# Will this change to a Trainium2 kernel pass its check?

The kernel runs 3 model parts in a row (ast, sdxl, stablelm) on the 8 cores of one Trainium2 chip. It is written with Tile and Bass and kept as a source tree under src/, which a build step joins into one file. The check builds it, runs it in the instruction-level simulator with the race detector on, and compares the outputs with a reference. The source before the change passes.

## The change

~~~diff
--- a/src/ast/attention.py
+++ b/src/ast/attention.py
@@ -9,9 +9,9 @@
 from src.common.shapes import CORES, PART, even_pieces
 from src.common.units import Attention, Unit
 def follow(env, i, cols):
-    columns = Gathered(env, f"a{i}.1", cfg.COLS)
+    columns = Gathered(env, f"a{i}.1", cfg.COLS, cfg.GATHER_WAVES)
     at = i * cfg.COLS
-    return Follow(env, env.tile("a.x")[:], env.tile(f"a{i}.n1")[:], "work0", cfg.EPS, columns.mine, columns.half, lambda k: cols.col("g_a", at + k), lambda k: cols.col("b_a", at + k))
+    return Follow(env, env.tile("a.x")[:], env.tile(f"a{i}.n1")[:], "work0", cfg.EPS, columns.mine, columns.size, lambda k: cols.col("g_a", at + k), lambda k: cols.col("b_a", at + k))
 def first(env, cols):
     ahead, x = follow(env, 0, cols), env.tile("a.x")
     with Section(env, "a0_norm") as s:
@@ -21,16 +21,16 @@
             ahead.added(at, size, s.do("dve", env.nc.vector.tensor_copy, x[:, here], env.tile("a.xin")[:, here]))
         ahead.end()
 def gather(env, i):
-    Gathered(env, f"a{i}.1", cfg.COLS).send()
+    Gathered(env, f"a{i}.1", cfg.COLS, cfg.GATHER_WAVES).send()
 def attend(env, i, cols):
-    source, weight = Gathered(env, f"a{i}.1", cfg.COLS), env.tile(f"a{i}.wqkv")
+    source, weight = Gathered(env, f"a{i}.1", cfg.COLS, cfg.GATHER_WAVES), env.tile(f"a{i}.wqkv")
     outs = [env.tile(f"a{i}.mu{u}") for u in range(3)]
     with Section(env, f"a{i}_attention") as s:
         banks = Banks(env)
         s.warm(banks.flat(3), cfg.WARM)
         made, columns = {}, [slice(j * PART, (j + 1) * PART) for j in range(3)]
         jobs = [Job(weight, columns[j], bank, lambda token, j=j: made.update({j: token})) for j, bank in enumerate((4, 6, 2))]
-        products.run(s, banks, source.group, jobs, products.halves(cfg.COLS), begun=env.stream.signal)
+        products.run(s, banks, source.group, jobs, source.rounds(), begun=env.stream.signal)
         keys = [qkv.key(s, banks, 4, part, slot, made[0], cols.col("b_k", i, part)) for slot, part in enumerate((LOW, HIGH))]
         queries = [qkv.query(s, banks, 6, part, unit, half, made[1], cols.col("b_q", i, part)) for unit, part, half in ((0, LOW, 0), (1, LOW, 1), (2, HIGH, None))]
         banks.release(4, 2, *keys)
@@ -38,8 +38,8 @@
         units = [Unit(u, slot, outs[u], (queries[u],), (keys[slot],), ()) for u, slot in enumerate((0, 0, 1))]
         work = Attention(s, banks, units)
         work.ahead(0, 0)
-        ready = qkv.value(s, banks, 2, PART, slice(0, 2), made[2], env.tile("vt0"), 7, cols.col("b_v", i))
-        work.ahead(0, 1, 2)
+        ready = qkv.value(s, banks, 2, PART, slice(0, 2), made[2], env.tile("vt0"), (6, 7), cols.col("b_v", i), lambda: work.ahead(0, 1))
+        work.ahead(0, 2)
         for unit in units:
             unit.ready_v = ready
         work.run()
--- a/src/ast/config.py
+++ b/src/ast/config.py
@@ -5,6 +5,7 @@
 WHOLE = 1
 HIDDEN = 3072 // CORES // PART
 WARM, WARM_UP, WARM_OUT, WARM_NORM, WARM_SUM = 18, 24, 6, 10, 8
+GATHER_WAVES = 3
 EPS = "eps5"
 PAIR, ALL = ("core_a", "core_b"), ("core_a", "core_b", "hbm")
 SHARDING = {
--- a/src/ast/mlp.py
+++ b/src/ast/mlp.py
@@ -9,13 +9,13 @@
 from src.common.shapes import PART
 from src.common.shares import Shares
 def follow(env, i, cols):
-    columns = Gathered(env, f"a{i}.2", cfg.COLS)
+    columns = Gathered(env, f"a{i}.2", cfg.COLS, cfg.GATHER_WAVES)
     at = i * cfg.COLS
-    return Follow(env, env.tile("a.x")[:], env.tile(f"a{i}.n2")[:], "work1", cfg.EPS, columns.mine, columns.half, lambda k: cols.col("g_m", at + k), lambda k: cols.col("b_m", at + k))
+    return Follow(env, env.tile("a.x")[:], env.tile(f"a{i}.n2")[:], "work1", cfg.EPS, columns.mine, columns.size, lambda k: cols.col("g_m", at + k), lambda k: cols.col("b_m", at + k))
 def gather(env, i):
-    Gathered(env, f"a{i}.2", cfg.COLS).send()
+    Gathered(env, f"a{i}.2", cfg.COLS, cfg.GATHER_WAVES).send()
 def forward(env, i, cols):
-    source, shares = Gathered(env, f"a{i}.2", cfg.COLS), Shares(env, f"a{i}", WAVES)
+    source, shares = Gathered(env, f"a{i}.2", cfg.COLS, cfg.GATHER_WAVES), Shares(env, f"a{i}", WAVES)
     weight = env.tile(f"a{i}.wup")
     with Section(env, f"a{i}_mlp") as s:
         banks = Banks(env)
--- a/src/ast/plan.py
+++ b/src/ast/plan.py
@@ -5,7 +5,7 @@
 from src.common.shapes import BF16, CORES, F32, HEAD, PART, SHARD
 FIRST_COLUMNS = cfg.LAYERS * 2 * cfg.COLS
 COLUMNS = cfg.LAYERS * (2 * cfg.COLS + 3 + cfg.HIDDEN)
-WAVES = (3, 3)
+WAVES = (3, 2, 1)
 def layer(i):
     a = f"a{i}"
     before, early = (("setup", "setup"), ("a0.sum", "a0.mnorm"))[i]
@@ -17,12 +17,12 @@
         Buffer(f"{a}.wup", [PART, cfg.COLS, cfg.HIDDEN * PART], BF16, mlp, f"{a}.up"),
         Buffer(f"{a}.wdown", [PART, cfg.HIDDEN, cfg.WIDTH], BF16, mlp, f"{a}.up"),
         Buffer(f"{a}.n1", [SHARD, cfg.WIDTH], BF16, before, f"{a}.norm"),
-        *gathered.buffers(f"{a}.1", cfg.COLS, SHARD, before, f"{a}.qkv", early),
+        *gathered.buffers(f"{a}.1", cfg.COLS, cfg.GATHER_WAVES, SHARD, before, f"{a}.qkv", early),
         *(Buffer(f"{a}.mu{u}", [HEAD, CORES, HALF], BF16, f"{a}.qkv", f"{a}.out") for u in range(2 * cfg.WHOLE + 1)),
         Buffer(f"{a}.mf", [HEAD, CORES, 2, HALF], BF16, f"{a}.qkv", f"{a}.out"),
         Buffer(f"{a}.ms", [HEAD, CORES, HALF], BF16, f"{a}.qkv", f"{a}.out"),
         Buffer(f"{a}.n2", [SHARD, cfg.WIDTH], BF16, f"{a}.out", f"{a}.mnorm"),
-        *gathered.buffers(f"{a}.2", cfg.COLS, SHARD, f"{a}.out", f"{a}.up", f"{a}.qkv"),
+        *gathered.buffers(f"{a}.2", cfg.COLS, cfg.GATHER_WAVES, SHARD, f"{a}.out", f"{a}.up", f"{a}.qkv"),
         Buffer(f"{a}.hid", [PART, cfg.HIDDEN, CORES * SHARD], BF16, f"{a}.up", f"{a}.up"),
         *shares.buffers(a, WAVES, f"{a}.mnorm", f"{a}.sum"),
     ]
--- a/src/common/follow.py
+++ b/src/common/follow.py
@@ -2,9 +2,9 @@
 from src.common.shapes import PART
 BANKS = ((4, 5), (6, 7))
 class Follow:
-    def __init__(self, env, x, normed, work, eps, columns, half, gain, bias, pick=slice(None)):
+    def __init__(self, env, x, normed, work, eps, columns, wave, gain, bias, pick=slice(None)):
         self.env, self.x, self.normed, self.work, self.eps = env, x, normed, work, eps
-        self.columns, self.half, self.gain, self.bias, self.pick = columns, half, gain, bias, pick
+        self.columns, self.wave, self.gain, self.bias, self.pick = columns, wave, gain, bias, pick
         self.rows, self.width = x.shape
     def begin(self, s, banks):
         self.s, self.norm = s, Norm(s, banks, self.env.tile(self.work), self.eps, self.rows)
@@ -15,10 +15,14 @@
     def end(self):
         self.norm.scale()
         blocks = self.normed.shape[1] // PART
-        halves = [range(at, min(at + self.half, blocks)) for at in range(0, blocks, self.half)]
-        applied = [self.apply(ks[0] * PART, (ks[-1] + 1) * PART) for ks in halves]
-        turned = [self.norm.turn(self.normed, ks, banks, needs) for ks, banks, needs in zip(halves, BANKS, applied)]
-        for ks, banks, (places, tokens) in zip(halves, BANKS, turned):
+        waves = [range(at, at + self.wave) for at in range(0, blocks, self.wave)]
+        applied = {}
+        for i, ks in enumerate(waves):
+            for j in (i, i + 1):
+                if j < len(waves) and j not in applied:
+                    applied[j] = self.apply(waves[j][0] * PART, (waves[j][-1] + 1) * PART)
+            banks = BANKS[i % 2]
+            places, tokens = self.norm.turn(self.normed, ks, banks, applied[i])
             self.norm.spread(ks, places, tokens, banks, self.columns, self.gain, self.bias, self.pick)
 class FollowRounded(Follow):
     def __init__(self, env, x, y, *rest, **more):
--- a/src/common/gathered.py
+++ b/src/common/gathered.py
@@ -1,28 +1,31 @@
 from src.common.arena import Buffer
 from src.common.shapes import BF16, CORES, PART
 GROUP = 4
-def buffers(tag, cols, sent, first, last, free):
-    half = [PART, cols // 2, sent]
+def buffers(tag, cols, waves, sent, first, last, free):
+    size = cols // waves
     return [
         b
-        for i in (0, 1)
+        for i in range(waves)
         for b in (
-            Buffer(f"{tag}.hs{i}", half, BF16, first, last),
-            Buffer(f"{tag}.h{i}", [PART, CORES, cols // 2, sent], BF16, free, last),
+            Buffer(f"{tag}.hs{i}", [PART, size, sent], BF16, first, last),
+            Buffer(f"{tag}.h{i}", [PART, CORES, size, sent], BF16, free, last),
         )
     ]
 class Gathered:
-    def __init__(self, env, tag, cols):
-        self.env, self.half = env, cols // 2
-        self.sent = [env.tile(f"{tag}.hs{i}") for i in (0, 1)]
-        self.every = [env.tile(f"{tag}.h{i}") for i in (0, 1)]
+    def __init__(self, env, tag, cols, waves):
+        self.env, self.size, self.waves = env, cols // waves, waves
+        assert self.size * waves == cols
+        self.sent = [env.tile(f"{tag}.hs{i}") for i in range(waves)]
+        self.every = [env.tile(f"{tag}.h{i}") for i in range(waves)]
     def mine(self, k):
-        return self.sent[k // self.half][:, k % self.half, :]
+        return self.sent[k // self.size][:, k % self.size, :]
     def send(self):
         flat = "p r k t -> p r (k t)", "p k t -> p (k t)"
         self.env.exchange.gather([(dst[:].rearrange(flat[0]), src[:].rearrange(flat[1])) for dst, src in zip(self.every, self.sent)])
+    def rounds(self):
+        return [range(at, at + self.size) for at in range(0, self.size * self.waves, self.size)]
     def tokens(self, k, cores, t=slice(None)):
-        return self.every[k // self.half][:, cores, k % self.half, t]
+        return self.every[k // self.size][:, cores, k % self.size, t]
     def group(self, k, i):
         return self.tokens(k, slice(i * GROUP, (i + 1) * GROUP))
 
--- a/src/common/mlp.py
+++ b/src/common/mlp.py
@@ -23,7 +23,7 @@
         return done
 def up(s, banks, source, depth, jobs):
     for first in range(0, len(jobs), len(PAIRS)):
-        rounds = [range(depth)] if first else products.halves(depth)
+        rounds = [range(depth)] if first else source.rounds()
         products.run(s, banks, source.group, jobs[first : first + len(PAIRS)], rounds, begun=None if first else s.env.stream.signal)
 def down(s, banks, hidden, weight, depth, shares, turn):
     env = s.env
--- a/src/common/products.py
+++ b/src/common/products.py
@@ -22,8 +22,6 @@
                     other()
             if last:
                 job.done(made)
-def halves(depth):
-    return [range(depth // 2), range(depth // 2, depth)]
 def pair(banks, bank, rows):
     return banks.view(bank, 2)[rows, :, :PIECE]
 def wide(ap):
--- a/src/common/qkv.py
+++ b/src/common/qkv.py
@@ -17,18 +17,19 @@
     if bias is None:
         return s.do("dve", env.nc.vector.tensor_scalar_mul, out, src, SCALE, needs=(made,))
     return s.do("dve", env.nc.vector.tensor_scalar, out=out, in0=src, scalar1=bias, scalar2=SCALE, op0=ALU.add, op1=ALU.mult, needs=(made,))
-def value(s, banks, bank, rows, slots, made, vt, spare, bias=None):
+def value(s, banks, bank, rows, slots, made, vt, spare, bias=None, between=lambda: None):
     env, half = s.env, TOKENS // PART // 2
     flat = evacuate(s, wide(vt[:rows, :]), pair(banks, bank, slice(0, rows)), bias, made)
     banks.release(bank, 2, flat)
-    out = banks.flat(spare)[:, : half * rows].rearrange("p (b n) -> p b n", n=rows)
+    between()
     tokens = []
-    for i in (0, 1):
+    for i, bank in enumerate(spare):
+        out = banks.flat(bank)[:, : half * rows].rearrange("p (b n) -> p b n", n=rows)
         for b in range(half):
             at = (i * half + b) * PART
-            turned = s.matmul(out[:, b, :], vt[:rows, at : at + PART], env.tile("ident")[:rows, :rows], needs=(flat, *banks.needs(spare)), mark=b == half - 1)
+            turned = s.matmul(out[:, b, :], vt[:rows, at : at + PART], env.tile("ident")[:rows, :rows], needs=(flat, *banks.needs(bank)), mark=b == half - 1)
         dst = env.tile("v")[:, i * half : (i + 1) * half, slots, :HEAD]
         tokens.append(s.do("act", env.nc.scalar.copy, dst, out.rearrange("p b (n e) -> p b n e", e=HEAD), needs=(turned,)))
-        banks.release(spare, 1, tokens[-1])
+        banks.release(bank, 1, tokens[-1])
     return tokens
 
--- a/src/common/rows.py
+++ b/src/common/rows.py
@@ -8,9 +8,10 @@
         follow.begin(s, banks)
         outs = [banks.flat(i)[:SHARD, :size] for i, (_, size) in enumerate(cuts)]
         s.warm(banks.flat(0), warm[0])
-        first = [(env.tile("ones")[:1, :SHARD], bias), *early]
         for out, (at, size) in zip(outs, cuts):
-            s.accumulate(out, [(lhs, rows[:, at : at + size]) for lhs, rows in first], stop=False, mark=False)
+            s.matmul(out, env.tile("ones")[:1, :SHARD], bias[:, at : at + size], stop=False)
+        for out, (at, size) in zip(outs, cuts):
+            s.accumulate(out, [(lhs, rows[:, at : at + size]) for lhs, rows in early], start=False, stop=False, mark=False)
         for out, (at, size) in zip(outs, cuts):
             made = s.accumulate(out, [(lhs, rows[:, at : at + size]) for lhs, rows in late], start=False)
             here = x[:, at : at + size]
--- a/src/common/section.py
+++ b/src/common/section.py
@@ -64,8 +64,8 @@
         for i, (lhs, rhs) in enumerate(pairs):
             token = self.matmul(out, lhs, rhs, start and i == 0, stop and i == last, needs if i == 0 else (), mark and i == last)
         return token
-    def warm(self, out, count):
+    def warm(self, out, count, needs=()):
         zeros = self.env.tile("zeros")
         for i in range(count):
-            self.matmul(out, zeros[:, : out.shape[0]], zeros[:, : out.shape[1]], mark=i == count - 1)
+            self.matmul(out, zeros[:, : out.shape[0]], zeros[:, : out.shape[1]], needs=needs, mark=i == count - 1)
 
--- a/src/common/units.py
+++ b/src/common/units.py
@@ -2,7 +2,7 @@
 from src.common.heads import HALF, UNIT
 from src.common.shapes import ACT, ALU, AXIS, BF16, F32, HEAD, PART, TOKENS
 BUFS = 2
-WARM = 8
+WARM = 4
 BLOCKS, CUTS = TOKENS // PART, UNIT // PART
 def buffers(first, last):
     return [
@@ -73,7 +73,7 @@
                 self.score(i, b)
     def run(self):
         n = len(self.units)
-        self.s.warm(self.banks.flat(6), WARM)
+        self.s.warm(self.banks.flat(5), WARM, self.banks.needs(5))
         self.turn(0)
         self.ahead(1, 0, 1)
         for i in range(n):
--- a/src/sdxl/attention.py
+++ b/src/sdxl/attention.py
@@ -10,12 +10,12 @@
 from src.sdxl import config as cfg, cross
 UNIT_SLOTS = (0, 0, 1, 1, 2)
 def follow(env, cols, before):
-    columns, (x, y) = Gathered(env, "s.1", cfg.COLS), before
-    return FollowRounded(env, x, y, env.tile("s.n1")[:], "work0", cfg.EPS, columns.mine, columns.half, lambda k: cols.col("g_a", k), lambda k: cols.col("b_a", k))
+    columns, (x, y) = Gathered(env, "s.1", cfg.COLS, cfg.GATHER_WAVES), before
+    return FollowRounded(env, x, y, env.tile("s.n1")[:], "work0", cfg.EPS, columns.mine, columns.size, lambda k: cols.col("g_a", k), lambda k: cols.col("b_a", k))
 def gather(env):
-    Gathered(env, "s.1", cfg.COLS).send()
+    Gathered(env, "s.1", cfg.COLS, cfg.GATHER_WAVES).send()
 def attend(env):
-    source, weight = Gathered(env, "s.1", cfg.COLS), env.tile("s.wqkv")
+    source, weight = Gathered(env, "s.1", cfg.COLS, cfg.GATHER_WAVES), env.tile("s.wqkv")
     outs = [env.tile(f"s.mu{u}") for u in range(len(UNIT_SLOTS))]
     with Section(env, "s_attention") as s:
         banks = Banks(env)
@@ -23,7 +23,7 @@
         made = {}
         def job(j, bank, rows=PART):
             return Job(weight, slice(j * PART, j * PART + rows), bank, lambda token: made.update({j: token}))
-        products.run(s, banks, source.group, [job(0, 4), job(1, 6), job(2, 2)], products.halves(cfg.COLS), begun=env.stream.signal)
+        products.run(s, banks, source.group, [job(0, 4), job(1, 6), job(2, 2)], source.rounds(), begun=env.stream.signal)
         keys = [qkv.key(s, banks, bank, part, slot, made[j]) for slot, (j, bank, part) in enumerate(((0, 4, LOW), (0, 4, HIGH), (2, 2, LOW)))]
         places = ((1, 6, LOW, 0), (1, 6, LOW, 1), (1, 6, HIGH, 0), (1, 6, HIGH, 1), (2, 2, HIGH, None))
         queries = [qkv.query(s, banks, bank, part, unit, half, made[j]) for unit, (j, bank, part, half) in enumerate(places)]
@@ -34,8 +34,8 @@
         work = Attention(s, banks, units)
         beside = iter([lambda b=b: work.ahead(0, b) for b in range(3)])
         products.run(s, banks, source.group, [job(4, 6, HEAD), job(3, 4)], [range(cfg.COLS)], beside=beside)
-        ready = qkv.value(s, banks, 6, HEAD, slice(2, 3), made[4], env.tile("vt1"), 7)
-        ready += qkv.value(s, banks, 4, PART, slice(0, 2), made[3], env.tile("vt0"), 7)
+        ready = qkv.value(s, banks, 6, HEAD, slice(2, 3), made[4], env.tile("vt1"), (7, 7))
+        ready += qkv.value(s, banks, 4, PART, slice(0, 2), made[3], env.tile("vt0"), (7, 7))
         for unit in units:
             unit.ready_v = ready
         work.run()
--- a/src/sdxl/config.py
+++ b/src/sdxl/config.py
@@ -7,6 +7,7 @@
 MINE = (WHOLE + 1) * HEAD
 HIDDEN = 5120 // CORES // PART
 WARM, WARM_UP, WARM_OUT, WARM_NORM, WARM_SUM = 18, 24, 6, 10, 8
+GATHER_WAVES = 5
 EPS = "eps5"
 PAIR, ALL = ("core_a", "core_b"), ("core_a", "core_b", "hbm")
 SHARDING = {
--- a/src/sdxl/mlp.py
+++ b/src/sdxl/mlp.py
@@ -9,12 +9,12 @@
 from src.sdxl import config as cfg
 from src.sdxl.plan import WAVES
 def follow(env, cols):
-    columns = Gathered(env, "s.2", cfg.COLS)
-    return Follow(env, env.tile("s.x")[:], env.tile("s.n2")[:], "work0", cfg.EPS, columns.mine, columns.half, lambda k: cols.col("g_m", k), lambda k: cols.col("b_m", k))
+    columns = Gathered(env, "s.2", cfg.COLS, cfg.GATHER_WAVES)
+    return Follow(env, env.tile("s.x")[:], env.tile("s.n2")[:], "work0", cfg.EPS, columns.mine, columns.size, lambda k: cols.col("g_m", k), lambda k: cols.col("b_m", k))
 def gather(env):
-    Gathered(env, "s.2", cfg.COLS).send()
+    Gathered(env, "s.2", cfg.COLS, cfg.GATHER_WAVES).send()
 def forward(env, cols):
-    source, shares = Gathered(env, "s.2", cfg.COLS), Shares(env, "s", WAVES)
+    source, shares = Gathered(env, "s.2", cfg.COLS, cfg.GATHER_WAVES), Shares(env, "s", WAVES)
     gate, lin = env.tile("s.wgate"), env.tile("s.wup")
     with Section(env, "s_mlp") as s:
         banks = Banks(env)
--- a/src/sdxl/plan.py
+++ b/src/sdxl/plan.py
@@ -4,7 +4,7 @@
 from src.common.shapes import BF16, CORES, F32, HEAD, PART, SHARD
 from src.sdxl import config as cfg
 COLUMNS = 6 * cfg.COLS + 2 * cfg.HIDDEN
-WAVES = (5, 5)
+WAVES = (4, 3, 2, 1)
 SLOTS = cfg.WHOLE + 1
 def memory():
     return [
@@ -19,7 +19,7 @@
 def cross():
     pairs = cfg.WIDTH // PART
     return [
-        Buffer("s.wcq", [PART, cfg.COLS, cfg.WIDTH], BF16, "s.qkv", "s.cross"),
+        Buffer("s.wcq", [PART, cfg.COLS, cfg.WIDTH], BF16, "a1.up", "s.cross"),
         Buffer("s.wco", [PART, cfg.COLS, cfg.WIDTH], BF16, "s.qkv", "s.cout"),
         Buffer("s.cn", [SHARD, cfg.WIDTH], BF16, "s.out", "s.cross"),
         Buffer("s.ch", [PART, cfg.COLS, SHARD], BF16, "s.out", "s.cross"),
@@ -38,21 +38,21 @@
         *cross(),
         Buffer("s.x", [SHARD, cfg.WIDTH], F32, "s.norm", "s.sum"),
         Buffer("s.wqkv", [PART, cfg.COLS, 3 * cfg.MINE], BF16, "a1.qkv", "s.qkv"),
-        Buffer("s.wof", [PART, CORES, cfg.WIDTH], BF16, "s.qkv", "s.out"),
-        Buffer("s.wos", [HEAD, CORES // 2, cfg.WIDTH], BF16, "s.qkv", "s.out"),
+        Buffer("s.wof", [PART, CORES, cfg.WIDTH], BF16, "a1.qkv", "s.out"),
+        Buffer("s.wos", [HEAD, CORES // 2, cfg.WIDTH], BF16, "a1.qkv", "s.out"),
         Buffer("s.wgate", [PART, cfg.COLS, cfg.HIDDEN * PART], BF16, "s.attn", "s.up"),
         Buffer("s.wup", [PART, cfg.COLS, cfg.HIDDEN * PART], BF16, "s.attn", "s.up"),
         Buffer("s.wdown", [PART, cfg.HIDDEN, cfg.WIDTH], BF16, "s.attn", "s.up"),
         Buffer("s.n1", [SHARD, cfg.WIDTH], BF16, "a1.sum", "s.norm"),
-        *gathered.buffers("s.1", cfg.COLS, SHARD, "a1.sum", "s.qkv", "a1.mnorm"),
+        *gathered.buffers("s.1", cfg.COLS, cfg.GATHER_WAVES, SHARD, "a1.sum", "s.qkv", "a1.mnorm"),
         *(Buffer(f"s.mu{u}", [HEAD, CORES, HALF], BF16, "s.qkv", "s.out") for u in range(2 * cfg.WHOLE + 1)),
         Buffer("s.mf", [PART, CORES, 2, HALF], BF16, "s.attn", "s.out"),
         Buffer("s.ms", [HEAD, CORES, HALF], BF16, "s.attn", "s.out"),
         Buffer("s.n2", [SHARD, cfg.WIDTH], BF16, "s.cout", "s.mnorm"),
-        *gathered.buffers("s.2", cfg.COLS, SHARD, "s.cout", "s.up", "s.cross"),
+        *gathered.buffers("s.2", cfg.COLS, cfg.GATHER_WAVES, SHARD, "s.cout", "s.up", "s.cross"),
         Buffer("s.hid", [PART, cfg.HIDDEN, CORES * SHARD], BF16, "s.up", "s.up"),
         *shares.buffers("s", WAVES, "s.mnorm", "s.sum"),
         Buffer("y1", [SHARD, cfg.WIDTH], BF16, "s.sum", "s.publish"),
-        Buffer("y1.all", [SHARD, CORES, cfg.WIDTH], BF16, "s.up", "l.out"),
+        Buffer("y1.all", [SHARD, CORES, cfg.WIDTH], BF16, "s.sum", "l.out"),
     ]
 
--- a/src/stablelm/attention.py
+++ b/src/stablelm/attention.py
@@ -8,18 +8,18 @@
 from src.stablelm.plan import EARLIEST, MEETINGS, ROWS
 from src.stablelm.project import BLOCKS, Projection
 def follow(env, cols, before):
-    columns, (x, y) = Gathered(env, "l", cfg.COLS), before
+    columns, (x, y) = Gathered(env, "l", cfg.COLS, cfg.GATHER_WAVES), before
     gain, bias = (lambda k: cols.col("g_a", k)), (lambda k: cols.col("b_a", k))
-    return FollowRounded(env, x, y, env.tile("l.n")[:], "work1", cfg.EPS, columns.mine, columns.half, gain, bias, slice(1, SHARD, 2))
+    return FollowRounded(env, x, y, env.tile("l.n")[:], "work1", cfg.EPS, columns.mine, columns.size, gain, bias, slice(1, SHARD, 2))
 def gather(env):
-    Gathered(env, "l", cfg.COLS).send()
+    Gathered(env, "l", cfg.COLS, cfg.GATHER_WAVES).send()
 def attend(env, cols):
     mixed = [env.tile(f"l.m{j}") for j in range(BLOCKS)]
     outs = [mixed[i // 2][i % 2 * HEAD : (i % 2 + 1) * HEAD, :] for i in range(cfg.HEADS)]
     with Section(env, "l_attention") as s:
         banks = Banks(env)
         s.warm(banks.flat(0), cfg.WARM)
-        work = Projection(s, banks, cols, Gathered(env, "l", cfg.COLS))
+        work = Projection(s, banks, cols, Gathered(env, "l", cfg.COLS, cfg.GATHER_WAVES))
         work.products()
         heads = Heads(s, banks, work.ready, outs)
         heads.run()
--- a/src/stablelm/config.py
+++ b/src/stablelm/config.py
@@ -7,6 +7,7 @@
 MINE = HEADS * HEAD
 TURNED = 16
 WARM = 16
+GATHER_WAVES = 4
 EPS = "eps6"
 ALL = ("core_a", "core_b", "hbm")
 SHARDING = {
--- a/src/stablelm/plan.py
+++ b/src/stablelm/plan.py
@@ -26,7 +26,7 @@
         *columns.buffers("l", COLUMNS, "l.vectors", "l.vectors", "l.qkv"),
         *tables(),
         Buffer("l.n", [SHARD, cfg.WIDTH], BF16, "s.sum", "l.norm"),
-        *gathered.buffers("l", cfg.COLS, cfg.SENT, "s.sum", "l.qkv", "s.mnorm"),
+        *gathered.buffers("l", cfg.COLS, cfg.GATHER_WAVES, cfg.SENT, "s.sum", "l.qkv", "s.down"),
         Buffer("l.wqkv", [PART, cfg.COLS, 3 * cfg.MINE], BF16, "s.up", "l.qkv"),
         Buffer("l.wo", [PART, cfg.COLS, cfg.MINE], BF16, "s.up", "l.out"),
         *(Buffer(f"l.flat{i}", [PART, cfg.TOKENS], BF16, "l.qkv", "l.qkv") for i in range(4)),
~~~

## Review

No result has been printed yet; the change reshapes Gathered, Shares waves, buffer lifetimes, PSUM banks and warm-up matmuls. Which files make up src, so that the code that places memory and orders accesses can be opened?

~~~text
$ wc -l src/*
    1 src/NAME
   57 src/ast/attention.py
   21 src/ast/config.py
   30 src/ast/layer.py
   33 src/ast/mlp.py
   40 src/ast/plan.py
   46 src/ast/weights.py
  206 src/build.py
   52 src/common/arena.py
   19 src/common/banks.py
   26 src/common/columns.py
   24 src/common/consts.py
   14 src/common/env.py
   18 src/common/exchange.py
   49 src/common/follow.py
   27 src/common/gathered.py
   42 src/common/heads.py
   20 src/common/matmul.py
   42 src/common/mlp.py
   46 src/common/norm.py
   30 src/common/products.py
    4 src/common/project.py
   33 src/common/qkv.py
   19 src/common/rows.py
   70 src/common/section.py
   18 src/common/shapes.py
   54 src/common/shares.py
   32 src/common/softmax.py
   18 src/common/stream.py
  100 src/common/units.py
   48 src/main.py
   16 src/schedule.py
   54 src/sdxl/attention.py
   19 src/sdxl/config.py
   82 src/sdxl/cross.py
   35 src/sdxl/layer.py
   29 src/sdxl/memory.py
   33 src/sdxl/mlp.py
   57 src/sdxl/plan.py
   36 src/sdxl/weights.py
   50 src/stablelm/attention.py
   79 src/stablelm/causal.py
   15 src/stablelm/config.py
   15 src/stablelm/layer.py
   39 src/stablelm/plan.py
   50 src/stablelm/project.py
   45 src/stablelm/rotary.py
   19 src/stablelm/weights.py
 1912 total
~~~

The listing showed 48 entries, with src/common/arena.py at 52 lines and src/schedule.py at 16. The change alters lifetimes of several Buffer entries. How does src/common/arena.py place buffers and order reuse of the same bytes?

~~~text
$ cat -n src/common/arena.py | sed -n '1,52p'
1	from src.common.shapes import F32
2	ALIGN = 64
3	class Buffer:
4	    def __init__(self, name, shape, dtype, first, last):
5	        self.name, self.shape, self.dtype = name, shape, dtype
6	        self.first, self.last = first, last
7	        size = 4 if dtype == F32 else 2
8	        for n in shape[1:]:
9	            size *= n
10	        self.bytes = -(-size // ALIGN) * ALIGN
11	        self.offset = None
12	def place(buffers, stages):
13	    number = {s: i for i, s in enumerate(stages)}
14	    spans = {b.name: (number[b.first], number[b.last]) for b in buffers}
15	    done, top = [], 0
16	    for b in sorted(buffers, key=lambda b: (spans[b.name][0] - spans[b.name][1], -b.bytes)):
17	        lo, hi = spans[b.name]
18	        busy = sorted((o.offset, o.offset + o.bytes) for o in done if spans[o.name][0] <= hi and lo <= spans[o.name][1])
19	        at = 0
20	        for start, end in busy:
21	            if at + b.bytes <= start:
22	                break
23	            at = max(at, end)
24	        b.offset = at
25	        done.append(b)
26	        top = max(top, at + b.bytes)
27	    return top
28	class Arena:
29	    def __init__(self, tc, stack, buffers, stages, limit):
30	        used = place(buffers, stages)
31	        assert used <= limit, f"SBUF plan takes {used} of {limit} bytes per partition"
32	        self.used, self.buffers, self.live = used, {b.name: b for b in buffers}, {}
33	        assert len(self.buffers) == len(buffers)
34	        self.by_tensor, self.turn = {}, dict.fromkeys(GROUPS, 0)
35	        self.pool = stack.enter_context(tc.sbuf_pool(name="arena", bufs=1))
36	        self.psum_pool = stack.enter_context(tc.psum_pool(name="banks", bufs=1))
37	    def known(self, tile):
38	        self.by_tensor[tile[:].tensor.name] = tile
39	        return tile
40	    def tile(self, name):
41	        if name not in self.live:
42	            b = self.buffers[name]
43	            self.live[name] = self.known(self.pool.tile(b.shape, b.dtype, name=name.replace(".", "_"), offset=b.offset))
44	        return self.live[name]
45	    def banks(self, first, shape, dtype=F32):
46	        return self.known(self.psum_pool.tile(shape, dtype, name=f"bank{first}", offset=first * BANK_BYTES))
47	    def psum(self, group, shape, dtype=F32):
48	        firsts = GROUPS[group]
49	        self.turn[group] += 1
50	        return self.banks(firsts[self.turn[group] % len(firsts)], shape, dtype)
51	BANK_BYTES = 2048
52	GROUPS = {"wide": (0, 2), "one": (4, 5, 6, 7)}
~~~

src/common/arena.py lines 16-26 place buffers by overlapping stage spans. The listing showed src/common/units.py at 100 lines, and the change moves its warm-up from bank 6 to bank 5 and cuts WARM to 4. Which banks do ahead, turn, score and run use, and under which needs?

~~~text
$ cat -n src/common/units.py | sed -n '1,80p'
1	from src.common.arena import Buffer
2	from src.common.heads import HALF, UNIT
3	from src.common.shapes import ACT, ALU, AXIS, BF16, F32, HEAD, PART, TOKENS
4	BUFS = 2
5	WARM = 8
6	BLOCKS, CUTS = TOKENS // PART, UNIT // PART
7	def buffers(first, last):
8	    return [
9	        b
10	        for i in range(BUFS)
11	        for b in (
12	            Buffer(f"weights{i}", [PART, BLOCKS, UNIT], BF16, first, last),
13	            Buffer(f"rinv{i}", [HEAD, UNIT], F32, first, last),
14	            Buffer(f"neg{i}", [PART, 8], BF16, first, last),
15	        )
16	    ]
17	class Unit:
18	    def __init__(self, unit, slot, out, ready_q, ready_k, ready_v):
19	        self.unit, self.slot, self.out, self.ready_q, self.ready_k, self.ready_v = unit, slot, out, ready_q, ready_k, ready_v
20	class Attention:
21	    def __init__(self, s, banks, units):
22	        self.s, self.env, self.banks, self.units = s, s.env, banks, units
23	        self.row, self.weighed, self.summed, self.mixed = {}, {}, {}, {}
24	    def work(self, name, i):
25	        return self.env.tile(f"{name}{i % BUFS}")
26	    def score(self, i, b):
27	        s, u, half, bank = self.s, self.units[i], TOKENS // 2, (CUTS * i + b) % 2 * 2
28	        q, k, out = self.env.tile("q")[:, u.unit, b * PART : (b + 1) * PART], self.env.tile("k")[:, u.slot, :], self.banks.view(bank, 2)[:, :, :half]
29	        needs = (*u.ready_q, *u.ready_k, *self.banks.needs(bank, 2))
30	        for h in (0, 1):
31	            made = s.matmul(out[:, h, :], q, k[:, h * half : (h + 1) * half], needs=needs, mark=h == 1)
32	        least = self.work("neg", i)[:, b : b + 1]
33	        self.least = s.do("dve", self.env.nc.vector.tensor_reduce, out=least, in_=out, axis=AXIS.XY, op=ALU.max, negate=True, needs=(made,))
34	        self.banks.release(bank, 2, self.least)
35	    def turn(self, i):
36	        s, env, bank = self.s, self.env, 7
37	        neg, row = self.work("neg", i), self.banks.flat(bank)[:1, :UNIT]
38	        needs = (self.least, *self.banks.needs(bank))
39	        for b in range(CUTS):
40	            turned = s.matmul(row[:, b * PART : (b + 1) * PART], neg[:, b : b + 1], env.tile("ident")[:], needs=needs, mark=b == CUTS - 1)
41	        self.row[i] = s.do("dve", env.nc.vector.tensor_copy, env.tile("q")[HEAD : HEAD + 1, self.units[i].unit, :], row, needs=(turned,))
42	        self.banks.release(bank, 1, self.row[i])
43	    def weigh(self, i, j):
44	        s, u, bank = self.s, self.units[i], 4
45	        out, k = self.banks.view(bank, 2)[:, :, :UNIT], self.env.tile("k")[:, u.slot, :]
46	        for n in (0, 1):
47	            at = (2 * j + n) * PART
48	            made = s.matmul(out[:, n, :], k[:, at : at + PART], self.env.tile("q")[:, u.unit, :], needs=(self.row[i], *self.banks.needs(bank, 2)), mark=n == 1)
49	        token = s.do("act", self.env.nc.scalar.activation, self.work("weights", i)[:, 2 * j : 2 * j + 2, :], out, ACT.Exp, needs=(made, self.summed.get(i - BUFS)))
50	        self.weighed[i, j] = token
51	        self.banks.release(bank, 2, token)
52	    def sum(self, i, j):
53	        s, u, bank = self.s, self.units[i], 6
54	        out, v, weights = self.banks.flat(bank)[:, :UNIT], self.env.tile("v"), self.work("weights", i)
55	        pairs = [(v[:, b, u.slot, :], weights[:, b, :]) for b in (2 * j, 2 * j + 1)]
56	        needs = (self.weighed[i, j], *u.ready_v, *(self.banks.needs(bank) if j == 0 else ()))
57	        self.summed[i] = s.accumulate(out, pairs, needs, j == 0, 2 * j + 2 == BLOCKS, 2 * j + 2 == BLOCKS)
58	    def log(self, i):
59	        sums, needs = self.banks.flat(6)[HEAD:, :UNIT], (self.summed[i], self.mixed.get(i - BUFS))
60	        self.logs = self.s.do("act", self.env.nc.scalar.activation, self.work("rinv", i)[:], sums, ACT.Ln, needs=needs)
61	    def invert(self, i):
62	        rinv = self.work("rinv", i)[:]
63	        self.inverse = self.s.do("act", self.env.nc.scalar.activation, rinv, rinv, ACT.Exp, scale=-1.0, needs=(self.logs,))
64	    def divide(self, i):
65	        s, by_core, bank = self.s, "p (s t) -> p s t", 6
66	        sums, inverse = (ap.rearrange(by_core, t=HALF) for ap in (self.banks.flat(bank)[:HEAD, :UNIT], self.work("rinv", i)[:]))
67	        out = self.units[i].out
68	        self.mixed[i] = s.do("dve", self.env.nc.vector.tensor_tensor, out=out[:], in0=sums, in1=inverse, op=ALU.mult, needs=(self.inverse,))
69	        self.banks.release(bank, 1, self.mixed[i], self.inverse)
70	    def ahead(self, i, *blocks):
71	        if i < len(self.units):
72	            for b in blocks:
73	                self.score(i, b)
74	    def run(self):
75	        n = len(self.units)
76	        self.s.warm(self.banks.flat(6), WARM)
77	        self.turn(0)
78	        self.ahead(1, 0, 1)
79	        for i in range(n):
80	            self.weigh(i, 0)
~~~

src/common/units.py line 76 warms bank 6 without needs and is to warm bank 5 under banks.needs(5). Reused bytes and banks are the suspected hazards. What does banks.py define for release and needs?

~~~text
$ grep -rnE . src/common/banks.py
1:from src.common.shapes import F32, PART
2:TILES = ((0, 2), (2, 2), (4, 2), (6, 2))
3:COLUMNS = 512
4:class Banks:
5:    def __init__(self, env):
6:        self.tiles = [(first, count, env.arena.banks(first, [PART, count, COLUMNS], F32)) for first, count in TILES]
7:        self.free = [()] * 8
8:    def view(self, bank, count=1):
9:        for first, n, tile in self.tiles:
10:            if first <= bank and bank + count <= first + n:
11:                return tile[:, bank - first : bank - first + count, :]
12:        raise AssertionError((bank, count))
13:    def flat(self, bank):
14:        return self.view(bank)[:, 0, :]
15:    def needs(self, bank, count=1):
16:        return [token for i in range(bank, bank + count) for token in self.free[i]]
17:    def release(self, bank, count, *tokens):
18:        for i in range(bank, bank + count):
19:            self.free[i] = tokens
~~~

The plans are to hand Shares waves of (3, 2, 1) and (4, 3, 2, 1) in place of two equal waves. How does src/common/shares.py size its buffers, split blocks and number its exchanges by wave?

~~~text
$ cat -n src/common/shares.py | sed -n '1,54p'
1	from src.common.arena import Buffer
2	from src.common.banks import Banks
3	from src.common.section import Section
4	from src.common.shapes import ALU, BF16, CORES, PART, SHARD
5	PER_BANK = 4
6	def buffers(tag, waves, first, last):
7	    return [
8	        b
9	        for i, n in enumerate(waves)
10	        for b in (
11	            Buffer(f"{tag}.part{i}", [PART, CORES, n, SHARD], BF16, first, last),
12	            Buffer(f"{tag}.shares{i}", [PART, CORES * n * SHARD], BF16, first, last),
13	        )
14	    ]
15	class Shares:
16	    def __init__(self, env, tag, waves):
17	        self.env, self.tag, self.waves = env, tag, waves
18	        self.parts = [env.tile(f"{tag}.part{i}") for i in range(len(waves))]
19	        self.shares = [env.tile(f"{tag}.shares{i}") for i in range(len(waves))]
20	    def part(self, c):
21	        for tile, n in zip(self.parts, self.waves):
22	            if c < n:
23	                return tile[:, :, c, :]
24	            c -= n
25	    def wave(self, c):
26	        return next(i for i in range(len(self.waves)) if c < sum(self.waves[: i + 1]))
27	    def send(self):
28	        flat, waves = "p s c t -> p s (c t)", []
29	        for dst, src in zip(self.shares, self.parts):
30	            waves.append([(dst[:].rearrange("p (s f) -> p s f", s=CORES), src[:].rearrange(flat))])
31	        self.env.exchange.swap(waves)
32	    def add(self, x, bias, follow, warm):
33	        env = self.env
34	        with Section(env, f"{self.tag}_sum") as s:
35	            banks, at, bank = Banks(env), 0, 0
36	            follow.begin(s, banks)
37	            s.warm(banks.flat(0), warm[0])
38	            for tile, n in zip(self.shares, self.waves):
39	                for first in range(0, n, PER_BANK):
40	                    count = min(PER_BANK, n - first)
41	                    width = count * PART
42	                    out, here = banks.flat(bank)[:, :width], x[:, at : at + width]
43	                    s.matmul(out, env.tile("ones")[:1, :], bias[:, at : at + width], stop=False)
44	                    for j in range(count):
45	                        starts = [(r * n + first + j) * SHARD for r in (CORES - 1, *range(CORES - 1))]
46	                        pairs = [(tile[:, start : min(start + PART, tile.shape[1])], env.tile("ident")[:]) for start in starts]
47	                        for i, (lhs, rhs) in enumerate(pairs):
48	                            last = i == CORES - 1 and j == count - 1
49	                            made = s.matmul(out[: lhs.shape[1], j * PART : (j + 1) * PART], lhs, rhs, False, last, mark=last)
50	                    token = s.do("dve", env.nc.vector.tensor_tensor, out=here, in0=here, in1=out[:SHARD], op=ALU.add, needs=(made,))
51	                    follow.added(at, width, token)
52	                    at, bank = at + width, bank + 1
53	            s.warm(banks.flat(7), warm[1])
54	            follow.end()
~~~

src/common/shares.py lines 38-52 give every piece of a wave its own bank, so (4, 3, 2, 1) takes banks 0 to 3. Follow.end now reuses BANKS[i % 2] from wave 2 on. Does src/common/norm.py order that reuse and hold enough statistics slots?

~~~text
$ cat -n src/common/norm.py | sed -n '1,46p'
1	from src.common.shapes import ACT, ALU, PART
2	STAT = 6
3	MEAN, VAR, RSTD = 48, 49, 50
4	WORK = 64
5	class Norm:
6	    def __init__(self, s, banks, work, eps, rows):
7	        self.s, self.env, self.banks, self.work, self.eps, self.rows, self.count = s, s.env, banks, work, eps, rows, 0
8	    def one(self, column):
9	        return self.work[: self.rows, column : column + 1]
10	    def slot(self):
11	        self.count += 1
12	        return self.work[: self.rows, (self.count - 1) * STAT : self.count * STAT]
13	    def stats(self, view, *needs):
14	        self.last = self.s.do("dve", self.env.nc.vector.bn_stats, out=self.slot(), in_=view, needs=needs)
15	    def again(self, index):
16	        src = self.work[: self.rows, index * STAT : (index + 1) * STAT]
17	        self.last = self.s.do("dve", self.env.nc.vector.tensor_copy, self.slot(), src, needs=(self.last,))
18	    def scale(self):
19	        s, nc = self.s, self.env.nc
20	        stats = self.work[: self.rows, : self.count * STAT].rearrange("p (n s) -> p n s", s=STAT)
21	        both = s.do("dve", nc.vector.bn_aggr, out=self.work[: self.rows, MEAN : MEAN + 2], in_=stats, needs=(self.last,))
22	        log = s.do("act", nc.scalar.activation, self.one(RSTD), self.one(VAR), ACT.Ln, bias=self.env.tile(self.eps)[: self.rows, :], needs=(both,))
23	        self.ready = s.do("act", nc.scalar.activation, self.one(RSTD), self.one(RSTD), ACT.Exp, scale=-0.5, needs=(log,))
24	    def apply(self, out, view):
25	        nc = self.env.nc
26	        return self.s.do("dve", nc.vector.tensor_scalar, out=out, in0=view, scalar1=self.one(MEAN), scalar2=self.one(RSTD), op0=ALU.subtract, op1=ALU.mult, needs=(self.ready,))
27	    def turn(self, normed, ks, banks, needs):
28	        ident, places, tokens = self.env.tile("ident"), {}, [None, None]
29	        for i, k in enumerate(ks):
30	            out = self.banks.flat(banks[i % 2])[:, i // 2 * self.rows : (i // 2 + 1) * self.rows]
31	            places[k] = out
32	            last = i >= len(ks) - 2
33	            token = self.s.matmul(out, normed[:, k * PART : (k + 1) * PART], ident[: self.rows, : self.rows], needs=(*needs, *self.banks.needs(banks[i % 2])), mark=last)
34	            if last:
35	                tokens[i % 2] = token
36	        return places, tokens
37	    def spread(self, ks, places, tokens, banks, out, gain, bias, pick):
38	        s, nc, done = self.s, self.env.nc, [None, None]
39	        for i, k in enumerate(ks):
40	            src, needs = places[k][:, pick], (tokens[i % 2],)
41	            if i % 2:
42	                done[1] = s.do("act", nc.scalar.activation, out(k), src, ACT.Identity, bias=bias(k), scale=gain(k), needs=needs)
43	            else:
44	                done[0] = s.do("dve", nc.vector.tensor_scalar, out=out(k), in0=src, scalar1=gain(k), scalar2=bias(k), op0=ALU.mult, op1=ALU.add, needs=needs)
45	        for bank, token in zip(banks, done):
46	            self.banks.release(bank, 1, token)
~~~

The reuse of banks (4, 5) and (6, 7) is the PSUM hazard of Follow.end. What do apply, added and FollowRounded do in the whole of src/common/follow.py?

~~~text
$ cat -n src/common/follow.py | sed -n '1,49p'
1	from src.common.norm import Norm
2	from src.common.shapes import PART
3	BANKS = ((4, 5), (6, 7))
4	class Follow:
5	    def __init__(self, env, x, normed, work, eps, columns, half, gain, bias, pick=slice(None)):
6	        self.env, self.x, self.normed, self.work, self.eps = env, x, normed, work, eps
7	        self.columns, self.half, self.gain, self.bias, self.pick = columns, half, gain, bias, pick
8	        self.rows, self.width = x.shape
9	    def begin(self, s, banks):
10	        self.s, self.norm = s, Norm(s, banks, self.env.tile(self.work), self.eps, self.rows)
11	    def added(self, at, size, token):
12	        self.norm.stats(self.x[:, at : at + size], token)
13	    def apply(self, at, end):
14	        return [self.norm.apply(self.normed[:, at:end], self.x[:, at:end])]
15	    def end(self):
16	        self.norm.scale()
17	        blocks = self.normed.shape[1] // PART
18	        halves = [range(at, min(at + self.half, blocks)) for at in range(0, blocks, self.half)]
19	        applied = [self.apply(ks[0] * PART, (ks[-1] + 1) * PART) for ks in halves]
20	        turned = [self.norm.turn(self.normed, ks, banks, needs) for ks, banks, needs in zip(halves, BANKS, applied)]
21	        for ks, banks, (places, tokens) in zip(halves, BANKS, turned):
22	            self.norm.spread(ks, places, tokens, banks, self.columns, self.gain, self.bias, self.pick)
23	class FollowRounded(Follow):
24	    def __init__(self, env, x, y, *rest, **more):
25	        super().__init__(env, x, *rest, **more)
26	        self.y, self.pieces = y, []
27	    def added(self, at, size, token):
28	        here = self.y[:, at : at + size]
29	        rounded = self.s.do("act", self.env.nc.scalar.copy, here, self.x[:, at : at + size], needs=(token,))
30	        self.norm.stats(here, rounded)
31	        self.pieces.append((at, size))
32	    def apply(self, at, end):
33	        tokens = []
34	        if at < self.width:
35	            stop = min(end, self.width)
36	            tokens.append(self.norm.apply(self.normed[:, at:stop], self.y[:, at:stop]))
37	            self.first = self.first or tokens[0]
38	        if end > self.width:
39	            start, out = max(at, self.width), self.env.nc.vector.tensor_copy
40	            tokens.append(self.s.do("dve", out, self.normed[:, start:end], self.normed[:, start - self.width : end - self.width], needs=(self.first,)))
41	        return tokens
42	    def end(self):
43	        self.first, repeated = None, self.normed.shape[1] - self.width
44	        for i, (at, size) in enumerate(self.pieces):
45	            if at + size <= repeated:
46	                self.norm.again(i)
47	            elif at < repeated:
48	                self.norm.stats(self.y[:, at:repeated])
49	        super().end()
~~~

src/common/arena.py places by stage numbers, so moved lifetimes need the stage list. Which order do the stages in src/schedule.py have, and how many are there?

~~~text
$ grep -rnE . src/schedule.py
1:STAGES = (
2:    ["setup", "a0.norm", "a.vectors", "a0.qkv", "a0.attn", "s.vectors", "a0.out", "a0.mnorm", "a0.up", "a0.down", "a0.sum"]
3:    + ["a1.norm", "s.memory", "a1.qkv", "a1.attn", "l.vectors", "a1.out", "a1.mnorm", "a1.up", "a1.down", "l.tables", "a1.sum"]
4:    + ["s.norm", "s.qkv", "s.attn", "s.out", "a.publish", "s.cross", "s.cout", "s.mnorm", "s.up", "s.down", "s.sum"]
5:    + ["l.norm", "s.publish", "l.qkv", "l.attn", "l.out", "l.end"]
6:)
7:FIRST, LAST = STAGES[0], STAGES[-1]
8:def run(env, work, loads):
9:    assert set(work) == set(STAGES), set(work) ^ set(STAGES)
10:    for stage in STAGES:
11:        before = env.stream.signals
12:        with env.nc.named_scope(stage):
13:            work[stage]()
14:            for name, make in loads:
15:                if env.arena.buffers[name].first == stage:
16:                    env.stream.load(name.replace(".", "_"), make(), env.stream.signals if env.stream.signals > before else 0)
~~~

products.run gets source.rounds() in place of halves, so three or five rounds instead of two. How does src/common/products.py call begun, group waits and start flags for more than two rounds?

~~~text
$ cat -n src/common/products.py | sed -n '1,30p'
1	import itertools
2	from src.common.gathered import GROUP
3	from src.common.shapes import SHARD
4	PIECE = GROUP * SHARD
5	class Job:
6	    def __init__(self, weight, cols, bank, done):
7	        self.weight, self.cols, self.bank, self.done = weight, cols, bank, done
8	        self.rows = cols.stop - cols.start
9	def run(s, banks, moving, jobs, rounds, ready=lambda k: (), beside=iter(()), begun=None):
10	    for part in rounds:
11	        last = part is rounds[-1]
12	        for job in jobs:
13	            for i in (0, 1):
14	                out = banks.flat(job.bank + i)[: job.rows, :PIECE]
15	                for k in part:
16	                    begin, end = part is rounds[0] and k == part[0], last and k == part[-1]
17	                    needs = (*ready(k), *(banks.needs(job.bank + i) if begin else ()))
18	                    made = s.matmul(out, job.weight[:, k, job.cols], moving(k, i), begin, end, needs, end and i == 1)
19	                    if begun and last:
20	                        begun = begun()
21	                for other in itertools.islice(beside, 1):
22	                    other()
23	            if last:
24	                job.done(made)
25	def halves(depth):
26	    return [range(depth // 2), range(depth // 2, depth)]
27	def pair(banks, bank, rows):
28	    return banks.view(bank, 2)[rows, :, :PIECE]
29	def wide(ap):
30	    return ap.rearrange("p (i n) -> p i n", n=PIECE)
~~~

src/common/products.py lines 16-20 handle any rounds. AST attention now turns v through banks 6 and 7, where the queries lie. Does src/ast/attention.py release banks 6 and 7 with the query tokens before value is called?

~~~text
$ cat -n src/ast/attention.py | sed -n '1,57p'
1	from src.ast import config as cfg, mlp
2	from src.common import heads, products, qkv, rows
3	from src.common.banks import Banks
4	from src.common.follow import Follow
5	from src.common.gathered import Gathered
6	from src.common.heads import HIGH, LOW
7	from src.common.products import Job
8	from src.common.section import Section
9	from src.common.shapes import CORES, PART, even_pieces
10	from src.common.units import Attention, Unit
11	def follow(env, i, cols):
12	    columns = Gathered(env, f"a{i}.1", cfg.COLS)
13	    at = i * cfg.COLS
14	    return Follow(env, env.tile("a.x")[:], env.tile(f"a{i}.n1")[:], "work0", cfg.EPS, columns.mine, columns.half, lambda k: cols.col("g_a", at + k), lambda k: cols.col("b_a", at + k))
15	def first(env, cols):
16	    ahead, x = follow(env, 0, cols), env.tile("a.x")
17	    with Section(env, "a0_norm") as s:
18	        ahead.begin(s, Banks(env))
19	        for at, size in even_pieces(cfg.WIDTH, 512):
20	            here = slice(at, at + size)
21	            ahead.added(at, size, s.do("dve", env.nc.vector.tensor_copy, x[:, here], env.tile("a.xin")[:, here]))
22	        ahead.end()
23	def gather(env, i):
24	    Gathered(env, f"a{i}.1", cfg.COLS).send()
25	def attend(env, i, cols):
26	    source, weight = Gathered(env, f"a{i}.1", cfg.COLS), env.tile(f"a{i}.wqkv")
27	    outs = [env.tile(f"a{i}.mu{u}") for u in range(3)]
28	    with Section(env, f"a{i}_attention") as s:
29	        banks = Banks(env)
30	        s.warm(banks.flat(3), cfg.WARM)
31	        made, columns = {}, [slice(j * PART, (j + 1) * PART) for j in range(3)]
32	        jobs = [Job(weight, columns[j], bank, lambda token, j=j: made.update({j: token})) for j, bank in enumerate((4, 6, 2))]
33	        products.run(s, banks, source.group, jobs, products.halves(cfg.COLS), begun=env.stream.signal)
34	        keys = [qkv.key(s, banks, 4, part, slot, made[0], cols.col("b_k", i, part)) for slot, part in enumerate((LOW, HIGH))]
35	        queries = [qkv.query(s, banks, 6, part, unit, half, made[1], cols.col("b_q", i, part)) for unit, part, half in ((0, LOW, 0), (1, LOW, 1), (2, HIGH, None))]
36	        banks.release(4, 2, *keys)
37	        banks.release(6, 2, *queries)
38	        units = [Unit(u, slot, outs[u], (queries[u],), (keys[slot],), ()) for u, slot in enumerate((0, 0, 1))]
39	        work = Attention(s, banks, units)
40	        work.ahead(0, 0)
41	        ready = qkv.value(s, banks, 2, PART, slice(0, 2), made[2], env.tile("vt0"), 7, cols.col("b_v", i))
42	        work.ahead(0, 1, 2)
43	        for unit in units:
44	            unit.ready_v = ready
45	        work.run()
46	def send(env, i):
47	    outs = [env.tile(f"a{i}.mu{u}") for u in range(3)]
48	    whole, middle = env.tile(f"a{i}.mf"), env.tile(f"a{i}.ms")
49	    env.exchange.swap([[(whole[:, :, h, :], outs[h][:]) for h in (0, 1)], [(middle[:], outs[2][:])]])
50	def out(env, i, cols):
51	    heads.clear_maxima(env)
52	    whole = env.tile(f"a{i}.mf")[:].rearrange("e r h t -> e r (h t)")
53	    middle = env.tile(f"a{i}.ms")[:].rearrange("e (j h) t -> e j (h t)", h=2)
54	    wof, wos = env.tile(f"a{i}.wof"), env.tile(f"a{i}.wos")
55	    early = [(whole[:, r, :], wof[:, r, :]) for r in range(CORES)]
56	    late = [(middle[:, j, :], wos[:, j, :]) for j in range(CORES // 2)]
57	    rows.project(env, f"a{i}_out", env.tile("a.x")[:], early, late, env.tile("a.bo")[:, i, :], mlp.follow(env, i, cols), warm=(cfg.WARM_OUT, cfg.WARM_NORM))
~~~

src/ast/attention.py line 37 releases 6 and 7 with the query tokens. The fit of the arena under its limit needs shape constants. Which values do the three config.py files and shapes.py give for COLS, WIDTH, HIDDEN, MINE, SHARD and TOKENS?

~~~text
$ grep -rnE '^(LAYERS|WIDTH|COLS|HIDDEN|WHOLE|MINE|MEM|MEM_COLS|SENT|TOKENS|HEADS|CORES|SHARD|PART|HEAD|HALF|UNIT|MINE|TURNED|used|SBUF|.*SHARD =).*=|arena.*used|limit of' src
src/main.py:22:SBUF_BYTES = 212_800
src/sdxl/config.py:2:WIDTH = 1280
src/sdxl/config.py:3:COLS = WIDTH // PART
src/sdxl/config.py:4:MEM = 128
src/sdxl/config.py:5:MEM_COLS = 2048 // PART
src/sdxl/config.py:6:WHOLE = 2
src/sdxl/config.py:7:MINE = (WHOLE + 1) * HEAD
src/sdxl/config.py:8:HIDDEN = 5120 // CORES // PART
src/sdxl/config.py:12:SHARDING = {
src/sdxl/attention.py:11:UNIT_SLOTS = (0, 0, 1, 1, 2)
src/common/shapes.py:2:CORES = 8
src/common/shapes.py:3:PART = 128
src/common/shapes.py:4:TOKENS = 768
src/common/shapes.py:5:SHARD = TOKENS // CORES
src/common/shapes.py:6:HEAD = 64
src/common/heads.py:5:HALF = SHARD // 2
src/common/heads.py:6:UNIT = CORES * HALF
src/common/heads.py:7:UNITS = 5
src/ast/config.py:2:LAYERS = 2
src/ast/config.py:3:WIDTH = 768
src/ast/config.py:4:COLS = WIDTH // PART
src/ast/config.py:5:WHOLE = 1
src/ast/config.py:6:HIDDEN = 3072 // CORES // PART
src/ast/config.py:10:SHARDING = {
src/stablelm/config.py:2:WIDTH = 2048
src/stablelm/config.py:3:COLS = WIDTH // PART
src/stablelm/config.py:4:TOKENS = 320
src/stablelm/config.py:5:SENT = 48
src/stablelm/config.py:6:HEADS = 32 // CORES
src/stablelm/config.py:7:MINE = HEADS * HEAD
src/stablelm/config.py:8:TURNED = 16
src/stablelm/config.py:12:SHARDING = {
~~~

WIDTH, COLS, SHARD and HEAD are now printed: COLS 6, 10 and 16 divide by 3, 5 and 4. A PSUM hazard is value turning through banks 6 and 7 while query readers may still hold them. Which engines evacuate in src/common/qkv.py, and which tokens do key, query and value return?

~~~text
$ cat -n src/common/qkv.py | sed -n '1,33p'
1	from src.common.gathered import GROUP
2	from src.common.heads import HALF, SCALE
3	from src.common.products import pair, wide
4	from src.common.shapes import ACT, ALU, HEAD, PART, SHARD, TOKENS
5	def key(s, banks, bank, rows, slot, made, bias=None):
6	    out = wide(s.env.tile("k")[:HEAD, slot, :])
7	    return evacuate(s, out, pair(banks, bank, rows), bias, made)
8	def evacuate(s, out, src, bias, *needs):
9	    if bias is None:
10	        return s.do("act", s.env.nc.scalar.copy, out, src, needs=needs)
11	    return s.do("act", s.env.nc.scalar.activation, out, src, ACT.Identity, bias=bias, needs=needs)
12	def query(s, banks, bank, rows, unit, half, made, bias=None):
13	    env = s.env
14	    out = env.tile("q")[:HEAD, unit, :].rearrange("p (g r t) -> p g r t", r=GROUP, t=HALF)
15	    src = pair(banks, bank, rows).rearrange("p g (r t) -> p g r t", t=SHARD)
16	    src = env.columns(src, env.odd * HALF, HALF) if half is None else src[..., half * HALF : (half + 1) * HALF]
17	    if bias is None:
18	        return s.do("dve", env.nc.vector.tensor_scalar_mul, out, src, SCALE, needs=(made,))
19	    return s.do("dve", env.nc.vector.tensor_scalar, out=out, in0=src, scalar1=bias, scalar2=SCALE, op0=ALU.add, op1=ALU.mult, needs=(made,))
20	def value(s, banks, bank, rows, slots, made, vt, spare, bias=None):
21	    env, half = s.env, TOKENS // PART // 2
22	    flat = evacuate(s, wide(vt[:rows, :]), pair(banks, bank, slice(0, rows)), bias, made)
23	    banks.release(bank, 2, flat)
24	    out = banks.flat(spare)[:, : half * rows].rearrange("p (b n) -> p b n", n=rows)
25	    tokens = []
26	    for i in (0, 1):
27	        for b in range(half):
28	            at = (i * half + b) * PART
29	            turned = s.matmul(out[:, b, :], vt[:rows, at : at + PART], env.tile("ident")[:rows, :rows], needs=(flat, *banks.needs(spare)), mark=b == half - 1)
30	        dst = env.tile("v")[:, i * half : (i + 1) * half, slots, :HEAD]
31	        tokens.append(s.do("act", env.nc.scalar.copy, dst, out.rearrange("p b (n e) -> p b n e", e=HEAD), needs=(turned,)))
32	        banks.release(spare, 1, tokens[-1])
33	    return tokens
~~~

src/common/qkv.py lines 18-19 and 29 show DVE query reads that PE awaits. Arena fit and the limits of five-wave collectives stay open. Does the changed kernel pass?

## Verdict

1. Waves: COLS 6, 10 and 16 divide by 3, 5 and 4; src/common/products.py lines 10-24 accept more gathered tiles.
2. Follow PSUM: wave i+2 reuses a bank pair; src/common/norm.py line 33 waits on the tokens that lines 45-46 release. Closed.
3. FollowRounded copies: self.first covers wave 0 (src/common/follow.py lines 37-40). The last wave also copies wave 1, but by then DVE has spread wave 1, which awaits PE, which awaits that apply. Closed.
4. Shares: (4, 3, 2, 1) takes banks 0-3 (src/common/shares.py lines 38-52); 4 pieces plus 2 repeats take 36 statistics columns, below 48. Closed.
5. Banks: AST v turns in 6 and 7 await the query tokens (src/ast/attention.py line 37). Block 1 scores in bank 2 after value releases it. The bank 5 warm-up awaits its release. Closed.
6. Arena: y1.all and l.h start later, which frees space at s.up. The fit under 212800 was only estimated and weighs most; it is open, as are the limits of five-wave collectives. A fit is likely.

Forecast: passes.

## The check

~~~text
tile_stack_ast_sdxl_stablelm.py: 46 modules, 1763 lines
Relative error of output 0 in the simulator: 3.862e-03
Relative error of output 1 in the simulator: 4.693e-03
Relative error of output 2 in the simulator: 4.713e-03
1 passed
~~~

## What the pass rests on

The changed kernel passed with relative errors of 3.862e-03, 4.693e-03 and 4.713e-03, which does not show why. In src/common/norm.py line 33 PE waits for the release of a bank that Follow.end now hands out again in wave 2. Does the check fail without that wait?

Norm.turn line 33 makes PE wait on banks.needs, the tokens of the spread that last read the bank. Follow.end uses BANKS[i % 2], so wave 2 writes banks 4 and 5 again. The DVE read of bank 4 in wave 0 stays ordered through the apply of wave 2, which DVE runs after it. The ACT read of bank 5 (line 42) has no other order before the PE write of wave 2. Without the wait the race detector should report this write after read as a data race.

~~~diff
--- a/src/common/norm.py
+++ b/src/common/norm.py
@@ -30,7 +30,7 @@
             out = self.banks.flat(banks[i % 2])[:, i // 2 * self.rows : (i // 2 + 1) * self.rows]
             places[k] = out
             last = i >= len(ks) - 2
-            token = self.s.matmul(out, normed[:, k * PART : (k + 1) * PART], ident[: self.rows, : self.rows], needs=(*needs, *self.banks.needs(banks[i % 2])), mark=last)
+            token = self.s.matmul(out, normed[:, k * PART : (k + 1) * PART], ident[: self.rows, : self.rows], needs=needs, mark=last)
             if last:
                 tokens[i % 2] = token
         return places, tokens
~~~

Worker 1 raised PsumBankConflict between the PE write of wave 2 and the Activation read of wave 0, on bank 5 of the bank tile that holds banks 4 and 5.

~~~text
tile_stack_ast_sdxl_stablelm.py: 46 modules, 1763 lines
E   concourse.bass_interp.WorkerRaceCondition: Worker process crashed during simulation: 1 (exit code 1), 2 (exit code 1), 3 (exit code 1), 4 (exit code 1), 5 (exit code 1), 6 (exit code 1), 7 (exit code 1), 8 (exit code 1)
E   Worker 1 raised bass_rust.PsumBankConflict: PSUM bank conflict (core 0): PE WRITE(bank4_149) and the earlier Activation READ(bank4_149) both use PSUM bank 5, partitions 0-31, and nothing orders them: the earlier instruction is Activation instruction #3 and engine PE is only synchronized with Activation instructions through #2. Two engines may not access one 2048-byte PSUM bank within the same 32-partition quadrant at the same time, reads included and whether or not their bytes overlap (here partitions 0-127 on Activation and 0-127 on PE): the bank is one single-ported RAM per partition and the hardware does not arbitrate. On trn2 the NEFF runs to completion and NRT reports TRAINIUM_NC_ERROR_TYPE_PSUM_COLLISION (NRT_EXEC_COMPLETED_WITH_ERR, code 1004), a colliding read can return corrupted data and a colliding Activation or DVE write is mostly dropped; measured for every pairing of a PE write, an Activation read or write and a DVE read or write in one block, clean across quadrants and across banks. Order the two with a semaphore wait, or put them on different banks. (neuron-cc's s
E   Prior Instruction I-173 : ACT Activation wait:S[DVE_88]>=10 out=[dt.bfloat16@a0_1_hs0_137_set+96:[[192, 128], [1, 96]]] in=[dt.float32@bank4_149_set+512:[[1024, 128], [1, 96]], dt.float32@a1st_cols_135_set+13:[[24, 128], [1, 1]], dt.float32@a1st_cols_135_set+1:[[24, 128], [1, 1]], 0] func=ActivationFunctionType.Identity  update:S[section1_act]++1 layer=timed_kernel/setup
E   Current Instruction I-184 :  PE Matmult out=[dt.float32@bank4_149_set+512:[[1024, 128], [1, 96]]] in=[dt.bfloat16@ident_119_set:[[128, 96], [1, 96]], dt.bfloat16@a0_n1_144_set+640:[[768, 96], [1, 128]]] start_tensor_calc=True stop_tensor_calc=True tile_size=(128, 128) tile_position=(0, 0)  update:S[section1_pe]++1 layer=timed_kernel/setup
E   Prior READ AP: PhysicalAccessPattern(ap=[[1024, 128], [1, 96]], offset=512, dtype=dt.float32, dynamic_ap_info=None, memref='bank4_149', memsetref='bank4_149_set', shape_register=None, bass_ap=None)
E   Current WRITE AP: PhysicalAccessPattern(ap=[[1024, 128], [1, 96]], offset=512, dtype=dt.float32, dynamic_ap_info=None, memref='bank4_149', memsetref='bank4_149_set', shape_register=None, bass_ap=None)
E   Prior Instruction Traceback:
E     File "test_sim_stack_ast_sdxl_stablelm.py", line 1161, in test_tile_stack_ast_sdxl_stablelm
E       _rtest()
E     File "test_sim_stack_ast_sdxl_stablelm.py", line 867, in test_tile_stack_ast_sdxl_stablelm
E       _ret = tile_stack_ast_sdxl_stablelm_kernel(tc, ins, outs)
E     File "src/main.py:48, in tile_stack_ast_sdxl_stablelm_kernel
E       schedule__run(env, work, [*ast_layer__loads(env), *sdxl_layer__loads(env), *stablelm_layer__loads(env)])
E     File "src/schedule.py:13, in schedule__run
E       work[stage]()
E     File "src/ast/layer.py:10, in <lambda>
E       "setup": lambda: ast_layer__setup(env, cols),
E     File "src/ast/layer.py:26, in ast_layer__setup
E       ast_attention__first(env, cols)
E     File "src/ast/attention.py:22, in ast_attention__first
E       ahead.end()
E     File "src/common/follow.py:26, in end
E       self.norm.spread(ks, places, tokens, banks, self.columns, self.gain, self.bias, self.pick)
E     File "src/common/norm.py:42, in spread
E       done[1] = s.do("act", nc.scalar.activation, out(k), src, common_shapes__ACT.Identity, bias=bias(k), scale=gain(k), needs=needs)
E     File "src/common/section.py:56, in do
E       return self.mark(engine, call(*args, **kwargs))
E   Current Instruction Traceback:
E     File "test_sim_stack_ast_sdxl_stablelm.py", line 1161, in test_tile_stack_ast_sdxl_stablelm
E       _rtest()
E     File "test_sim_stack_ast_sdxl_stablelm.py", line 867, in test_tile_stack_ast_sdxl_stablelm
E       _ret = tile_stack_ast_sdxl_stablelm_kernel(tc, ins, outs)
E     File "src/main.py:48, in tile_stack_ast_sdxl_stablelm_kernel
E       schedule__run(env, work, [*ast_layer__loads(env), *sdxl_layer__loads(env), *stablelm_layer__loads(env)])
E     File "src/schedule.py:13, in schedule__run
E       work[stage]()
E     File "src/ast/layer.py:10, in <lambda>
E       "setup": lambda: ast_layer__setup(env, cols),
E     File "src/ast/layer.py:26, in ast_layer__setup
E       ast_attention__first(env, cols)
...
E       token = self.s.matmul(out, normed[:, k * common_shapes__PART : (k + 1) * common_shapes__PART], ident[: self.rows, : self.rows], needs=needs, mark=last)
E     File "src/common/section.py:60, in matmul
E       instruction = self.env.nc.tensor.matmul(out, lhsT=lhs, rhs=rhs, start=start, stop=stop)
E   (The other workers' errors are in this exception's `raised`, and on stderr.)
1 failed
~~~

## Why

Follow.end in src/common/follow.py now hands out bank pairs (4, 5) and (6, 7) in turn, so wave 2 writes banks 4 and 5 again. In src/common/norm.py, spread releases each bank with the token of its last reader (lines 45-46), and turn makes PE wait on those tokens (line 33). With that wait removed, the check failed: worker 1 raised PsumBankConflict on bank 5 of bank4_149, between the Activation read of wave 0 and the PE write of wave 2. The runs do not isolate the moved lifetimes, the arena fit, the added waves or the other bank changes.

Here the banks of Follow.end held where each pair served one wave, as before the change, or where PE waited for the previous reader; they failed where bank 5 was reused without a wait for its Activation reader.

Read before the verdict: src/common/arena.py:1-52, src/common/units.py:1-80, src/common/shares.py:1-54, src/common/norm.py:1-46, src/common/follow.py:1-49, src/common/products.py:1-30, src/ast/attention.py:1-57, src/common/qkv.py:1-33.
